# Will this change to a Trainium2 kernel pass its check?

The kernel runs 3 model parts in a row (whispe, codegen350, persimmon) on the 8 cores of one Trainium2 chip. It is written with Tile and Bass and kept as a source tree under src/, which a build step joins into one file. The check builds it, runs it in the instruction-level simulator with the race detector on, and compares the outputs with a reference. The source before the change passes.

## The change

~~~diff
--- a/src/common/arena.py
+++ b/src/common/arena.py
@@ -29,9 +29,9 @@
 D, END_D = lay(END_C, ("wu3", [128, 16, 1024], BF))
 E, END_E = lay(
     END_D,
-    ("ident", [128, 128], BF), ("ones", [128, 128], BF), ("onef", [1, 128], F32), ("sel", [128, 2, 32], BF),
-    ("quad", [128, 4, 32], F32), ("nquad", [128, 4, 32], F32), ("mask_qk", [128, 128], BF), ("mask_kq", [128, 128], BF),
-    ("swap", [128, 128], BF), ("s16", [128, 16], F32), ("s32", [128, 32], F32), ("half", [128, 1], F32), ("eps", [1, 3], F32),
+    ("ident", [128, 128], BF), ("ones", [128, 128], BF), ("sel", [128, 2, 32], BF),
+    ("quad", [128, 4, 32], F32), ("mask_qk", [128, 128], BF), ("mask_kq", [128, 128], BF),
+    ("swap", [128, 128], BF), ("s16", [128, 16], F32), ("s32", [128, 32], F32), ("half", [128, 1], F32),
     ("veca", [9, 256], BF), ("vecb", [24, 256], BF), ("cola", [128, 4, 9], F32), ("colb", [128, 4, 24], F32),
     ("bd1", [1, 1024], BF), ("bd2", [1, 1024], BF),
     ("vecq", [128, 256], BF), ("spread", [128, 128], BF), ("tableq", [128, 4, 256], BF),
@@ -47,6 +47,7 @@
 )
 E0, _ = lay(E["pe"][2], ("wide", [128, 2, 4, 128], BF))
 PRELUDE = ("s16", "s32", "veca")
+assert A3["wd3"][2] + 6 * 4096 <= A["wq1"][2]
 assert END_A3 <= END_A and END_B2 <= END_B and END_E <= TOP, (END_A3 - END_A, END_B2 - END_B, END_E - TOP)
 class Arena:
     def __init__(self, nc, stack):
--- a/src/common/consts.py
+++ b/src/common/consts.py
@@ -1,13 +1,10 @@
-from src.common.kit import ALU, AX, BF, EPS, row, rows_of
+from src.common.kit import ALU, AX, BF, row, rows_of
 def units(K):
     nc, m = K.nc, K.mem
     nc.gpsimd.memset(m.ident[:], 1.0)
     nc.gpsimd.affine_select(out=m.ident[:], in_=m.ident[:], pattern=[[-1, 128]], compare_op=ALU.is_equal, fill=0.0, base=0, channel_multiplier=1)
     nc.vector.memset(m.ones[:], 1.0)
-    nc.vector.memset(m.onef[:], 1.0)
     nc.vector.memset(m.half[:], -0.5)
-    nc.vector.memset(m.eps[:], 0.0)
-    nc.vector.memset(m.eps[0:1, 1:2], EPS)
     nc.vector.memset(m.sel[:], 0.0)
     nc.vector.tensor_reduce(out=m.s16[:], in_=m.ident[:].rearrange("k (r p) -> k p r", r=8), axis=AX.X, op=ALU.add)
     for T in range(2):
@@ -15,7 +12,6 @@
     nc.vector.tensor_reduce(out=m.s32[:], in_=m.ident[:].rearrange("k (j t) -> k t j", j=4), axis=AX.X, op=ALU.add)
     for j in range(4):
         nc.vector.tensor_scalar(out=m.quad[:, j, :], in0=m.s32[:], scalar1=0.25, scalar2=None, op0=ALU.mult)
-        nc.vector.tensor_scalar(out=m.nquad[:, j, :], in0=m.s32[:], scalar1=-0.25, scalar2=None, op0=ALU.mult)
 def masks(K):
     nc, m = K.nc, K.mem
     for mask, sign in ((m.mask_qk, 1), (m.mask_kq, -1)):
@@ -41,4 +37,7 @@
         part = m.veca[:, v:256:2] if v < 2 else m.veca[:, 128 * (v - 2) : 128 * (v - 1)]
         nc.tensor.transpose(out[:, 32 * v : 32 * v + 9], part, m.ident[0:9, 0:9])
     nc.vector.tensor_copy(out=m.cola[:], in_=out[:, 0:128].rearrange("p (v r) -> p v r", v=4)[:, :, 0:9])
+def warm(K, n, bank):
+    for _ in range(n):
+        K.pe.matmul(K.mem.bank(bank)[:, 0:128], lhsT=K.mem.ident[:], rhs=K.mem.ident[:], start=True, stop=True)
 
--- a/src/common/exchange.py
+++ b/src/common/exchange.py
@@ -2,6 +2,7 @@
 HERE, SHARED, SENT = 16, 32, 16
 def hello(K):
     K.pool.remote_sem_update_broadcast(K.sem.hello, K.sem.sent, bir_kernel_barrier=CORES)
+def wait_hello(K):
     K.pool.wait_ge(K.sem.hello, HERE)
 def _send(K, dst, src, arrival, sent, **pattern):
     K.pool.remote_dma_broadcast_einops(dst, src, remote_sem=arrival, local_sem=sent, **pattern)
--- a/src/common/quadnorm.py
+++ b/src/common/quadnorm.py
@@ -1,34 +1,32 @@
 from src.common.exchange import HERE, gather
-from src.common.kit import ALU, BF
+from src.common.kit import ALU, BF, EPS
 DV0 = 12
 def chain_bank(K, q):
     return K.mem.bank(7 if q < 3 else 6)
 def read(K, q, src):
     S, st, mv = K.sem, K.mem.stat[:, q, :], K.mem.mv[:, q, :]
     K.dve.bn_stats(out=st, in_=src).then_inc(S.dv, 1)
-    K.dve.wait_ge(S.dv, DV0 + 3 * q + 1)
+    K.dve.wait_ge(S.dv, DV0 + 4 * q + 1)
     K.dve.bn_aggr(out=mv, in_=st).then_inc(S.dv, 1)
-    K.dve.wait_ge(S.dv, DV0 + 3 * q + 2)
+    K.dve.wait_ge(S.dv, DV0 + 4 * q + 2)
     K.dve.scalar_tensor_tensor(out=mv[:, 1:2], in0=mv[:, 0:1], scalar=mv[:, 0:1], in1=mv[:, 1:2], op0=ALU.mult, op1=ALU.add).then_inc(S.cmb, 1)
 def combine(K, q):
     S, m = K.sem, K.mem
-    out = chain_bank(K, q)[:, 256:259]
-    flat = lambda t: t[:].rearrange("k j t -> k (j t)")
     K.pe.wait_ge(S.cmb, q + 1)
-    K.pe.matmul(out, lhsT=m.onef[:], rhs=m.eps[:], start=True, stop=False)
-    K.pe.matmul(out[:, 0:2], lhsT=flat(m.quad), rhs=m.mv[:, q, :], start=False, stop=False)
-    K.pe.matmul(out[:, 2:3], lhsT=flat(m.nquad), rhs=m.mv[:, q, 0:1], start=False, stop=True).then_inc(S.cmo, 1)
+    K.pe.matmul(chain_bank(K, q)[:, 256:258], lhsT=m.quad[:].rearrange("k j t -> k (j t)"), rhs=m.mv[:, q, :], start=True, stop=True).then_inc(S.cmo, 1)
 def finish(K, q, src, gain=None, bias=None):
     S, m = K.sem, K.mem
-    mom = chain_bank(K, q)[:, 256:259]
+    mom = chain_bank(K, q)[:, 256:258]
     cent, out, var, rstd = m.cent[:, q % 2, :], m.hq[:, q % 2, :], m.var[:, q : q + 1], m.rstd[:, q : q + 1]
     K.dve.wait_ge(S.cmo, q + 1)
-    K.dve.tensor_scalar(out=var, in0=mom[:, 0:1], scalar1=mom[:, 2:3], scalar2=mom[:, 1:2], op0=ALU.mult, op1=ALU.add).then_inc(S.vr, 1)
+    K.dve.tensor_scalar(out=var, in0=mom[:, 0:1], scalar1=mom[:, 0:1], scalar2=mom[:, 1:2], op0=ALU.mult, op1=ALU.subtract).then_inc(S.dv, 1)
+    K.dve.wait_ge(S.dv, DV0 + 4 * q + 3)
+    K.dve.tensor_scalar(out=var, in0=var, scalar1=-1.0, scalar2=EPS, op0=ALU.mult, op1=ALU.add).then_inc(S.vr, 1)
     K.pool.wait_ge(S.vr, q + 1)
     K.pool.tensor_tensor(out=rstd, in0=var, in1=m.half[:], op=ALU.pow).then_inc(S.pw, 1)
     if gain is not None:
         K.dve.scalar_tensor_tensor(out=cent, in0=src, scalar=mom[:, 0:1], in1=gain, op0=ALU.subtract, op1=ALU.mult).then_inc(S.dv, 1)
-        K.dve.wait_ge(S.dv, DV0 + 3 * q + 3)
+        K.dve.wait_ge(S.dv, DV0 + 4 * q + 4)
     K.dve.wait_ge(S.pw, q + 1)
     if q >= 2:
         K.dve.wait_ge(S.tq, q - 1)
--- a/src/common/stream.py
+++ b/src/common/stream.py
@@ -1,11 +1,13 @@
 from src.common.sems import RING
-def stream(K, first, loads):
+def stream(K, first, loads, depth=RING):
     ring = K.sem.ring
     for k, (dst, src, *gates) in enumerate(loads, first):
         for gate in gates:
             K.sp.wait_ge(*gate)
         if k >= RING:
             K.sp.wait_ge(ring[k % RING], 16 * (k // RING))
+        if k >= depth and depth < RING:
+            K.sp.wait_ge(ring[(k - depth) % RING], 16 * ((k - depth) // RING + 1))
         K.sp.dma_start(out=dst, in_=src).then_inc(ring[k % RING], 16)
 def landed(K, k):
     return K.sem.ring[k % RING], 16 * (k // RING + 1)
--- a/src/persimmon/config.py
+++ b/src/persimmon/config.py
@@ -3,7 +3,7 @@
 NAME = "persimmon_"
 CHUNKS, TILES, PIECES = 16, 8, 4
 BLOCK = 5
-LOADS = [*(f"wu{i}" for i in range(8)), "bd", *(f"wd{i}" for i in range(8))]
+LOADS = [*(f"wu{i}" for i in range(8)), *(f"wd{i}" for i in range(8)), "bd"]
 GROUPS_OF_WU = 2
 def load(name):
     return len(FIRST) + len(SECOND) + LOADS.index(name)
--- a/src/persimmon/loads.py
+++ b/src/persimmon/loads.py
@@ -6,7 +6,7 @@
     up = m.wu3[:].rearrange("p (g u) n -> p g u n", u=2)
     return [
         *[(up[:, g], wu[:, g]) for g in range(8)],
+        *[(m.wd3[:, k], wd[:, k], (S.q, 9) if k < 6 else (S.zp, 3)) for k in range(8)],
         (m.bd3[:], row(w("b_down")), (S.up, 12)),
-        *[(m.wd3[:, k], wd[:, k], (S.zp, 3)) for k in range(8)],
     ]
 
--- a/src/schedule.py
+++ b/src/schedule.py
@@ -7,6 +7,7 @@
 from src.codegen350 import tables
 from src.common import attention, consts, exchange, quadnorm, stream, vectors
 from src.common.exchange import HERE, SENT, SHARED
+from src.persimmon import config as third
 from src.persimmon import ffn as ffn3
 from src.persimmon import loads as loads3
 from src.persimmon import norm as norm3
@@ -23,16 +24,20 @@
 def whispe_heads(K):
     A = first.HEADS
     K.act.preload_act_table_set("natural_log_exp_and_others")
+    consts.warm(K, 44, 6)
     for b in range(3):
         for i in (2 * b, 2 * b + 1):
             norm_in.stats(K, i)
         for i in (2 * b, 2 * b + 1):
             norm_in.normalize(K, i)
             norm_in.turn(K, i)
+        if b == 0:
+            consts.warm(K, 12, 6)
         norm_in.gain(K, b)
         qkv.project(K, b)
         for x in range(3):
             qkv.keep(K, b, x)
+    exchange.hello(K)
     tables.widen(K)
     vectors.quad_tables(K)
     K.pe.wait_ge(K.sem.hev, 20)
@@ -50,19 +55,22 @@
             attention.piece(K, A, b, b, k)
             if k:
                 attention.values(K, A, b, b, k - 1)
-            if b < 2 and k in (2, 4):
-                attention.score_half(K, A, b + 1, b + 1, k // 2 - 1)
-            if b == 2 and k == 2:
+            if b < 2 and k in (1, 3):
+                attention.score_half(K, A, b + 1, b + 1, k // 2)
+            if b == 2 and k == 0:
+                quadnorm.combine(K, 0)
                 oproj.finish(K, 0)
-            if b == 2 and k == 4:
+            if b == 2 and k == 3:
                 quadnorm.turn(K, 0, 0)
+            if b and k == 4:
+                oproj.project(K, b - 1)
         attention.values(K, A, b, b, 5)
+        if b == 0:
+            exchange.wait_hello(K)
         oproj.deal_mix(K, b)
-        if b:
-            oproj.project(K, b - 1)
-            quadnorm.combine(K, b - 1)
         if b < 2:
             attention.maxima_row(K, A, b + 1, b + 1)
+    quadnorm.combine(K, 1)
 def whispe_ffn(K):
     oproj.finish(K, 1)
     quadnorm.turn(K, 1, 1)
@@ -144,6 +152,10 @@
         if m % 2:
             ffn3.relu(K, m - 1)
             ffn3.relu(K, m)
+        if m == 5:
+            for f in (3, 4):
+                K.dve.wait_ge(K.sem.r_y[f], SHARED)
+            K.dve.nop().then_inc(K.sem.got1, 1)
         if m == 2:
             out2.add(K, 0)
             out2.send(K, 0)
@@ -160,9 +172,6 @@
     for f in range(3):
         K.sp.wait_ge(S.r_y[f], SHARED)
     K.sp.nop().then_inc(S.got0, 1)
-    for f in (3, 4):
-        K.dve.wait_ge(S.r_y[f], SHARED)
-    K.dve.nop().then_inc(S.got1, 1)
     K.pool.wait_ge(S.sent, 23 * SENT)
     K.pool.wait_ge(S.sent_p0, 6 * SENT)
     K.pool.wait_ge(S.sent_p1, 4 * SENT)
@@ -170,14 +179,17 @@
         K.act.wait_ge(S.r_z[n], HERE)
     K.pool.nop().then_inc(S.fin, 1)
     K.act.nop().then_inc(S.fin, 1)
+def weights(K):
+    stream.stream(K, 0, loads1.first_loads(K))
+    stream.stream(K, first.load("vb0"), loads1.loads(K))
+    stream.stream(K, second.load("bd"), loads2.loads(K), depth=2)
+    stream.stream(K, third.load("wu0"), loads3.loads(K), depth=2)
 def layers(K):
     S, m = K.sem, K.mem
     prelude(K)
     done = {(S.got0, 1): [K.y0[:, :]], (S.got1, 1): [K.y1[:, :]], (S.fin, 2): [*(t[:] for t in m.placed), m.psum[:]]}
     with K.tc.tile_critical(name="layers", done=done):
-        exchange.hello(K)
-        every = [*loads1.loads(K), *loads2.loads(K), *loads3.loads(K)]
-        stream.stream(K, 0, every)
+        weights(K)
         whispe_heads(K)
         whispe_rounds(K)
         whispe_ffn(K)
--- a/src/whispe/loads.py
+++ b/src/whispe/loads.py
@@ -1,20 +1,24 @@
 import concourse.bass as bass
 from src.common.kit import quarter, row, rows_of
 from src.common.stream import by_chunk, chunked
+def first_loads(K):
+    m, w = K.mem, lambda n: K.ins["whispe_" + n]
+    x = lambda i: (m.x[:, i, :], w("x")[128 * i : 128 * i + 128, :])
+    return [
+        x(0), x(1),
+        (chunked(m.wq1[:]), by_chunk(w("w_q"))), (chunked(m.wk1[:]), by_chunk(w("w_k"))),
+        x(2), x(3), (chunked(m.wv1[:]), by_chunk(w("w_v"))), x(4), x(5),
+    ]
 def loads(K):
     m, w = K.mem, lambda n: K.ins["whispe_" + n]
     other = lambda n: K.ins[n]
     pid = K.sp.partition_id()
-    x = lambda i: (m.x[:, i, :], w("x")[128 * i : 128 * i + 128, :])
     mine = w("x").rearrange("(b s t) n -> s t b n", b=3, s=8)[bass.ds(pid, 1)].rearrange("o t b n -> (o t) b n")
     xq = lambda j: (m.xq[rows_of(j)], mine[:, :, quarter(j)])
     wo = w("w_o").rearrange("(s p) n -> p s n", s=8)
     wu, wd = by_chunk(w("w_up")), w("w_down").rearrange("(k p) n -> p k n", p=128)
     wide = lambda vec: vec[:].rearrange("(r c) -> r c", c=256)
     return [
-        x(0), x(1),
-        (chunked(m.wq1[:]), by_chunk(w("w_q"))), (chunked(m.wk1[:]), by_chunk(w("w_k"))),
-        x(2), x(3), (chunked(m.wv1[:]), by_chunk(w("w_v"))), x(4), x(5),
         (m.vecb[0:2], wide(w("b_up"))), (m.vecb[2:4], wide(other("codegen350_b_up"))),
         (m.vecb[4:8], wide(other("persimmon_b_up"))), (m.vecb[8:16], wide(other("persimmon_g_m"))), (m.vecb[16:24], wide(other("persimmon_b_m"))),
         *[(m.vecq[rows_of(a)][0:4], v[:].rearrange("(j c) -> j c", j=4)) for a, v in enumerate((w("g_m"), w("b_m"), other("codegen350_g_a"), other("codegen350_b_a")))],
~~~

## Review

The change edits memory placement in src/common/arena.py: onef, nquad and eps leave group E, and an assertion on wd3 and wq1 is added. Which tiles of the whole arena lie under wd3, and where do they end?

~~~text
$ cat -n src/common/arena.py | sed -n '1,80p'
1	from math import prod
2	from concourse import mybir
3	from src.common.kit import BF, F32
4	BASE, TOP = 16512, 229344
5	def lay(at, *rows):
6	    plan = {}
7	    for name, shape, dtype in rows:
8	        plan[name] = (shape, dtype, at)
9	        at += (prod(shape[1:]) * (4 if dtype == F32 else 2) + 31) // 32 * 32
10	    return plan, at
11	A, END_A = lay(
12	    BASE,
13	    ("x", [128, 6, 1024], BF), ("h1", [128, 8, 768], BF),
14	    ("wq1", [128, 8, 128], BF), ("wk1", [128, 8, 128], BF), ("wv1", [128, 8, 128], BF),
15	    ("bv1", [1, 128], BF), ("bo1", [1, 1024], BF),
16	)
17	A3, END_A3 = lay(BASE, ("wd3", [128, 8, 2048], BF))
18	B, END_B = lay(END_A, ("wo1", [128, 8, 1024], BF), ("wu1", [128, 8, 512], BF), ("wd1", [128, 4, 1024], BF))
19	B2, END_B2 = lay(
20	    END_A,
21	    ("turn_q", [128, 2, 256], BF), ("turn_1", [128, 2, 256], F32), ("turn_2", [128, 2, 256], F32), ("turn_v", [128, 256], BF),
22	    ("h3", [128, 16, 256], BF), ("relu3", [128, 4, 256], F32), ("bd3", [1, 2048], BF), ("land3", [128, 4, 8, 128], BF),
23	)
24	C, END_C = lay(
25	    END_B,
26	    ("wq2", [128, 8, 128], BF), ("wk2", [128, 8, 128], BF), ("wv2", [128, 8, 128], BF),
27	    ("wo2", [128, 1024], BF), ("wu2", [128, 8, 512], BF), ("wd2", [128, 4, 1024], BF),
28	)
29	D, END_D = lay(END_C, ("wu3", [128, 16, 1024], BF))
30	E, END_E = lay(
31	    END_D,
32	    ("ident", [128, 128], BF), ("ones", [128, 128], BF), ("onef", [1, 128], F32), ("sel", [128, 2, 32], BF),
33	    ("quad", [128, 4, 32], F32), ("nquad", [128, 4, 32], F32), ("mask_qk", [128, 128], BF), ("mask_kq", [128, 128], BF),
34	    ("swap", [128, 128], BF), ("s16", [128, 16], F32), ("s32", [128, 32], F32), ("half", [128, 1], F32), ("eps", [1, 3], F32),
35	    ("veca", [9, 256], BF), ("vecb", [24, 256], BF), ("cola", [128, 4, 9], F32), ("colb", [128, 4, 24], F32),
36	    ("bd1", [1, 1024], BF), ("bd2", [1, 1024], BF),
37	    ("vecq", [128, 256], BF), ("spread", [128, 128], BF), ("tableq", [128, 4, 256], BF),
38	    ("cos", [128, 512], BF), ("sin", [128, 512], BF), ("rcos", [128, 4, 16], BF), ("rsin", [128, 4, 16], BF),
39	    ("stat1", [128, 6, 2, 6], F32), ("mv1", [128, 6, 2], F32), ("rstd1", [128, 6], F32),
40	    ("qn", [128, 768], BF), ("kn", [128, 768], BF), ("qa", [65, 2, 768], BF), ("ka", [65, 2, 768], BF), ("v", [128, 6, 128], BF),
41	    ("mcol", [128, 2, 4], BF), ("pT", [128, 4, 2, 256], BF), ("lnsum", [128, 256], F32), ("rsum", [128, 256], F32),
42	    ("mixT", [128, 5, 256], BF), ("mixg", [128, 3, 8, 32], BF), ("xq", [128, 3, 256], BF), ("z", [128, 3, 256], F32),
43	    ("stat", [128, 6, 6], F32), ("mv", [128, 6, 2], F32), ("var", [128, 6], F32), ("rstd", [128, 6], F32),
44	    ("cent", [128, 2, 256], F32), ("hq", [128, 2, 256], BF), ("hT", [128, 6, 256], BF),
45	    ("every", [128, 3, 8, 256], BF), ("hid", [128, 2, 4, 256], BF), ("part", [128, 2, 2, 1024], BF), ("pe", [128, 3, 2, 1024], BF),
46	    ("y", [128, 5, 256], BF), ("y3", [128, 4, 128], BF),
47	)
48	E0, _ = lay(E["pe"][2], ("wide", [128, 2, 4, 128], BF))
49	PRELUDE = ("s16", "s32", "veca")
50	assert END_A3 <= END_A and END_B2 <= END_B and END_E <= TOP, (END_A3 - END_A, END_B2 - END_B, END_E - TOP)
51	class Arena:
52	    def __init__(self, nc, stack):
53	        stack.enter_context(nc.sbuf_tensor("arena", [128, TOP - BASE], mybir.dt.uint8))
54	        self.psum = stack.enter_context(nc.psum_tensor("banks", [128, 8 * 512], F32))
55	        self.placed = []
56	        for plan in (A, A3, B, B2, C, D, E, E0):
57	            for name, (shape, dtype, at) in plan.items():
58	                t = nc.alloc_sbuf_tensor_at(name, shape, dtype, offset=at)
59	                setattr(self, name, t)
60	                if name not in PRELUDE:
61	                    self.placed.append(t)
62	    def bank(self, i, n=1):
63	        return self.psum[:, 512 * i : 512 * (i + n)]
~~~

wd3 starts at BASE, and x and h1 take 12288 bytes each, so wd3 chunks 0 to 5 (6 times 4096 bytes) end where wq1 begins, over x and h1. src/persimmon/loads.py now gates those chunks on S.q at 9. Which lines name x, h1, S.q and S.zp, as increments, waits or accesses?

~~~text
$ grep -rnE '\.q\b|\bm\.x\b|mem\.x\b|\bh1\b|\.zp\b|wd3|\.up\b|\.hev\b' src
src/schedule.py:38:    K.pe.wait_ge(K.sem.hev, 20)
src/schedule.py:70:        ffn1.up(K, 0, m)
src/schedule.py:79:        ffn1.up(K, 1, m)
src/schedule.py:90:        ffn1.up(K, 2, m)
src/schedule.py:111:        ffn2.up(K, 1, m)
src/schedule.py:117:        ffn2.up(K, 0, m)
src/schedule.py:143:        ffn3.up(K, m)
src/common/arena.py:13:    ("x", [128, 6, 1024], BF), ("h1", [128, 8, 768], BF),
src/common/arena.py:17:A3, END_A3 = lay(BASE, ("wd3", [128, 8, 2048], BF))
src/common/ffn.py:11:    ins.then_inc(S.up, 1)
src/common/ffn.py:14:    K.act.wait_ge(S.up, t + 2 - t % 2)
src/whispe/norm_in.py:9:        ins = K.dve.bn_stats(out=st[:, g, :], in_=m.x[:, i, 512 * g : 512 * g + 512])
src/whispe/norm_in.py:22:    x = m.x[:, i, :]
src/whispe/norm_in.py:30:        K.pe.wait_ge(S.hev, 8)
src/whispe/norm_in.py:34:        ins = K.pe.transpose(turned(K, b)[:, c, at : at + 128], m.x[:, i, 256 * j + u : 256 * (j + 1) : 2], m.ident[:])
src/whispe/norm_in.py:44:        out, src = m.h1[:, c, block(b)], turned(K, b)[:, c, :]
src/whispe/norm_in.py:48:            K.act.activation(out=out, in_=src, func=ACT.Identity, scale=g, bias=bias).then_inc(S.hev, 1)
src/whispe/norm_in.py:51:        K.pe.wait_ge(K.sem.hev, 8 * b + c + 1)
src/whispe/norm_in.py:55:        K.pe.wait_ge(K.sem.hev, 16 + c + 1)
src/whispe/ffn.py:12:    ffn.up(K, b, m, K.mem.wu1, CHUNKS, lambda c: quadnorm.gathered(K, b, c))
src/whispe/loads.py:8:    x = lambda i: (m.x[:, i, :], w("x")[128 * i : 128 * i + 128, :])
src/whispe/qkv.py:18:            ins = K.pe.matmul(o[:, 256 * x : 256 * x + 256], lhsT=w[:, c, :], rhs=m.h1[:, c, block(b)], start=c == 0, stop=c == 7)
src/whispe/qkv.py:19:        ins.then_inc(S.q, 1)
src/whispe/qkv.py:25:            ins = K.pe.matmul(out, lhsT=m.h1[:, c, at : at + 128], rhs=m.wv1[:, c, :], start=False, stop=c == 7)
src/whispe/qkv.py:26:    ins.then_inc(S.q, 1)
src/whispe/qkv.py:29:    K.act.wait_ge(S.q, 3 * b + max(x + 1, 2))
src/whispe/oproj.py:29:    ins.then_inc(S.zp, 1)
src/whispe/oproj.py:30:    K.dve.wait_ge(S.zp, b + 1)
src/persimmon/ffn.py:16:    ffn.up(K, BLOCK, m, K.mem.wu3, CHUNKS, rhs)
src/persimmon/ffn.py:19:    K.act.wait_ge(S.up, t + 2 - t % 2)
src/persimmon/ffn.py:35:    ffn.down(K, BLOCK, n, T, [(hid(K)[:, k, :], mem.wd3[:, k, :]) for k in range(8)])
src/persimmon/loads.py:9:        (m.bd3[:], row(w("b_down")), (S.up, 12)),
src/persimmon/loads.py:10:        *[(m.wd3[:, k], wd[:, k], (S.zp, 3)) for k in range(8)],
src/codegen350/ffn.py:10:    ffn.up(K, i, m, mem.wu2, CHUNKS, lambda c: quadnorm.gathered(K, b, c))
src/codegen350/qkv.py:20:        ins.then_inc(S.q, 1)
src/codegen350/qkv.py:28:        K.act.wait_ge(S.q, Q0 + 3 * b + 2)
src/codegen350/qkv.py:30:    K.act.wait_ge(S.q, Q0 + 3 * b + 3)
~~~

src/whispe/qkv.py:19 and 26 increment S.q after the h1 reads, and the compute accesses to h1 and x stand in norm_in.py and qkv.py, with x also the target of loads in src/whispe/loads.py:8; order is still to be shown. The split stream in weights() needs indices that match the landed() waits. Where are load(), FIRST, SECOND, LOADS, RING, landed, ring and the groups of loads defined and used?

~~~text
$ grep -rnE '\bload\(|FIRST|SECOND|LOADS|RING|landed|\.ring|\bWD\b|GROUPS' src
src/common/stream.py:1:from src.common.sems import RING
src/common/stream.py:3:    ring = K.sem.ring
src/common/stream.py:7:        if k >= RING:
src/common/stream.py:8:            K.sp.wait_ge(ring[k % RING], 16 * (k // RING))
src/common/stream.py:9:        K.sp.dma_start(out=dst, in_=src).then_inc(ring[k % RING], 16)
src/common/stream.py:10:def landed(K, k):
src/common/stream.py:11:    return K.sem.ring[k % RING], 16 * (k // RING + 1)
src/common/vectors.py:2:from src.common.stream import landed
src/common/vectors.py:8:        K.pe.wait_ge(*landed(K, load(f"vq{a}")))
src/common/vectors.py:18:        K.pe.wait_ge(*landed(K, load(f"vb{i}")))
src/common/sems.py:1:RING = 8
src/common/sems.py:27:        self.ring = [tc.alloc_semaphore(f"ring{i}") for i in range(RING)]
src/whispe/config.py:5:LOADS = (
src/whispe/config.py:9:def load(name):
src/whispe/config.py:10:    return LOADS.index(name)
src/whispe/norm_in.py:2:from src.common.stream import landed
src/whispe/norm_in.py:7:    K.dve.wait_ge(*landed(K, load(f"x{i}")))
src/whispe/ffn.py:2:from src.common.stream import landed
src/whispe/ffn.py:9:            K.pe.wait_ge(*landed(K, load("wu0")))
src/whispe/ffn.py:10:            K.pe.wait_ge(*landed(K, load("wu1")))
src/whispe/ffn.py:22:        K.pe.wait_ge(*landed(K, load("wd0")))
src/whispe/ffn.py:30:            K.pe.wait_ge(*landed(K, load("wd1")))
src/whispe/qkv.py:2:from src.common.stream import landed
src/whispe/qkv.py:14:        K.pe.wait_ge(*landed(K, load(name)))
src/whispe/qkv.py:20:    K.pe.wait_ge(*landed(K, load("wv")))
src/whispe/out.py:3:from src.common.stream import landed
src/whispe/out.py:7:        K.pe.wait_ge(*landed(K, load("bd")))
src/whispe/oproj.py:5:from src.common.stream import landed
src/whispe/oproj.py:18:        K.pe.wait_ge(*landed(K, load("bo")))
src/whispe/oproj.py:20:            K.dve.wait_ge(*landed(K, load(f"xq{j}")))
src/whispe/oproj.py:26:            K.pe.wait_ge(*landed(K, load(f"wo{s // 2}")))
src/persimmon/config.py:1:from src.codegen350.config import LOADS as SECOND
src/persimmon/config.py:2:from src.whispe.config import LOADS as FIRST
src/persimmon/config.py:6:LOADS = [*(f"wu{i}" for i in range(8)), "bd", *(f"wd{i}" for i in range(8))]
src/persimmon/config.py:7:GROUPS_OF_WU = 2
src/persimmon/config.py:8:def load(name):
src/persimmon/config.py:9:    return len(FIRST) + len(SECOND) + LOADS.index(name)
src/persimmon/ffn.py:4:from src.common.stream import landed
src/persimmon/ffn.py:13:                K.pe.wait_ge(*landed(K, load(f"wu{c // 2}")))
src/persimmon/ffn.py:34:            K.pe.wait_ge(*landed(K, load(f"wd{k}")))
(61 lines in all)
~~~

The same diff edits the schedule. In src/schedule.py, what is the order of instructions around the edited hunks, and what stands between the x and h1 accesses and S.q at 9?

~~~text
$ cat -n src/schedule.py | sed -n '18,97p'
18	from src.whispe import out as out1
19	def prelude(K):
20	    consts.units(K)
21	    consts.masks(K)
22	    consts.first_vectors(K)
23	def whispe_heads(K):
24	    A = first.HEADS
25	    K.act.preload_act_table_set("natural_log_exp_and_others")
26	    for b in range(3):
27	        for i in (2 * b, 2 * b + 1):
28	            norm_in.stats(K, i)
29	        for i in (2 * b, 2 * b + 1):
30	            norm_in.normalize(K, i)
31	            norm_in.turn(K, i)
32	        norm_in.gain(K, b)
33	        qkv.project(K, b)
34	        for x in range(3):
35	            qkv.keep(K, b, x)
36	    tables.widen(K)
37	    vectors.quad_tables(K)
38	    K.pe.wait_ge(K.sem.hev, 20)
39	    K.pe.wait_ge(K.sem.hevv, 4)
40	    for T in range(2):
41	        attention.score_half(K, A, 0, 0, T)
42	    vectors.later_vectors(K)
43	    attention.maxima_row(K, A, 0, 0)
44	    tables.turn(K)
45	    K.pe.wait_ge(K.sem.aug, 12)
46	def whispe_rounds(K):
47	    A = first.HEADS
48	    for b in range(3):
49	        for k in range(6):
50	            attention.piece(K, A, b, b, k)
51	            if k:
52	                attention.values(K, A, b, b, k - 1)
53	            if b < 2 and k in (2, 4):
54	                attention.score_half(K, A, b + 1, b + 1, k // 2 - 1)
55	            if b == 2 and k == 2:
56	                oproj.finish(K, 0)
57	            if b == 2 and k == 4:
58	                quadnorm.turn(K, 0, 0)
59	        attention.values(K, A, b, b, 5)
60	        oproj.deal_mix(K, b)
61	        if b:
62	            oproj.project(K, b - 1)
63	            quadnorm.combine(K, b - 1)
64	        if b < 2:
65	            attention.maxima_row(K, A, b + 1, b + 1)
66	def whispe_ffn(K):
67	    oproj.finish(K, 1)
68	    quadnorm.turn(K, 1, 1)
69	    for m in range(4):
70	        ffn1.up(K, 0, m)
71	    oproj.project(K, 2)
72	    ffn1.down_first(K, 0)
73	    quadnorm.combine(K, 2)
74	    oproj.finish(K, 2)
75	    for n, T in ffn1.PIECES:
76	        ffn1.down(K, 0, n, T)
77	    quadnorm.turn(K, 2, 2)
78	    for m in range(4):
79	        ffn1.up(K, 1, m)
80	    out1.add(K, 0)
81	    norm2.read(K, 0)
82	    ffn1.down_first(K, 1)
83	    quadnorm.combine(K, 3)
84	    norm2.finish(K, 0)
85	    for n, T in ffn1.PIECES:
86	        ffn1.down(K, 1, n, T)
87	    quadnorm.turn(K, 3, 0)
88	    out1.send(K, 0)
89	    for m in range(4):
90	        ffn1.up(K, 2, m)
91	    out1.add(K, 1)
92	    norm2.read(K, 1)
93	    ffn1.down_first(K, 2)
94	    quadnorm.combine(K, 4)
95	    norm2.finish(K, 1)
96	    for n, T in ffn1.PIECES:
97	        ffn1.down(K, 2, n, T)
~~~

schedule.py:23-45 shows norm_in.stats, normalize, turn, gain and qkv.project per block; the load grep printed the order of persimmon's load names, but not that of whispe's and codegen350's. Hazards opened: warm's writes to bank 6 over live data; wd3 over x and h1; S.dv counts of 4 per block; bank and order changes from the earlier oproj.project and the moved combine; the ring indices; hello; the got1 wait inside the m loop. Which bank does turned() in norm_in.py use, and what orders x?

~~~text
$ cat -n src/whispe/norm_in.py | sed -n '1,64p'
1	from src.common.kit import ACT, ALU, BF, EPS, block
2	from src.common.stream import landed
3	from src.whispe.config import load
4	def stats(K, i):
5	    S, m = K.sem, K.mem
6	    st, mv, rstd = m.stat1[:, i], m.mv1[:, i, :], m.rstd1[:, i : i + 1]
7	    K.dve.wait_ge(*landed(K, load(f"x{i}")))
8	    for g in range(2):
9	        ins = K.dve.bn_stats(out=st[:, g, :], in_=m.x[:, i, 512 * g : 512 * g + 512])
10	    ins.then_inc(S.dv, 1)
11	    K.dve.wait_ge(S.dv, 2 * i + 1)
12	    K.dve.bn_aggr(out=mv, in_=st.rearrange("p g s -> p (g s)")).then_inc(S.dv, 1)
13	    K.dve.wait_ge(S.dv, 2 * i + 2)
14	    K.dve.tensor_scalar(out=rstd, in0=mv[:, 1:2], scalar1=EPS, scalar2=None, op0=ALU.add).then_inc(S.st, 1)
15	    if i >= 2:
16	        K.pool.wait_ge(S.aug, 4 * (i // 2))
17	    K.pool.wait_ge(S.st, i + 1)
18	    K.pool.tensor_tensor(out=rstd, in0=rstd, in1=m.half[:], op=ALU.pow).then_inc(S.pw1, 1)
19	def normalize(K, i):
20	    S, m = K.sem, K.mem
21	    K.dve.wait_ge(S.pw1, i + 1)
22	    x = m.x[:, i, :]
23	    K.dve.tensor_scalar(out=x, in0=x, scalar1=m.mv1[:, i, 0:1], scalar2=m.rstd1[:, i : i + 1], op0=ALU.subtract, op1=ALU.mult).then_inc(S.nrm, 1)
24	def turned(K, b):
25	    return K.mem.bank(2 * (b % 2), 2).bitcast(BF).rearrange("p (c t) -> p c t", c=8)
26	def turn(K, i):
27	    S, m, b = K.sem, K.mem, i // 2
28	    K.pe.wait_ge(S.nrm, i + 1)
29	    if b == 2 and i % 2 == 0:
30	        K.pe.wait_ge(S.hev, 8)
31	    for c in range(8):
32	        j, u = divmod(c, 2)
33	        at = 128 * (i % 2)
34	        ins = K.pe.transpose(turned(K, b)[:, c, at : at + 128], m.x[:, i, 256 * j + u : 256 * (j + 1) : 2], m.ident[:])
35	    ins.then_inc(S.tr, 1)
36	def gain(K, b):
37	    S, m = K.sem, K.mem
38	    engines = (K.act,) if b < 2 else (K.act, K.dve)
39	    for eng in engines:
40	        eng.wait_ge(S.tr, 2 * b + 2)
41	    for c in range(8):
42	        j, u = divmod(c, 2)
43	        g, bias = m.cola[:, u, j : j + 1], m.cola[:, u, 4 + j : 5 + j]
44	        out, src = m.h1[:, c, block(b)], turned(K, b)[:, c, :]
45	        if b == 2 and c >= 4:
46	            K.dve.tensor_scalar(out=out, in0=src, scalar1=g, scalar2=bias, op0=ALU.mult, op1=ALU.add).then_inc(S.hevv, 1)
47	        else:
48	            K.act.activation(out=out, in_=src, func=ACT.Identity, scale=g, bias=bias).then_inc(S.hev, 1)
49	def wait_chunk(K, b, c):
50	    if b < 2:
51	        K.pe.wait_ge(K.sem.hev, 8 * b + c + 1)
52	    elif c >= 4:
53	        K.pe.wait_ge(K.sem.hevv, c - 3)
54	    else:
55	        K.pe.wait_ge(K.sem.hev, 16 + c + 1)
~~~

norm_in.py:25 puts turned() in banks 0 to 3, away from warm's bank 6. PE's transposes wait S.nrm and so order x before S.tr. Still open is what the new oproj.project position does to the banks and tiles. Which banks, semaphores and loads do deal_mix, project and finish in oproj.py use?

~~~text
$ cat -n src/whispe/oproj.py | sed -n '1,60p'
1	from src.common import quadnorm
2	from src.common.attention import mix
3	from src.common.exchange import HERE, deal_tokens
4	from src.common.kit import ALU, quarter, rows_of
5	from src.common.stream import landed
6	from src.whispe.config import HEADS, load
7	def deal_mix(K, b):
8	    S, m = K.sem, K.mem
9	    mix(K, HEADS, b, b)
10	    K.pool.wait_ge(S.mix, b + 1)
11	    deal_tokens(K, m.mixg[:, b], m.mixT[:, b, :], S.r_mix[b])
12	def project(K, b):
13	    S, m, out = K.sem, K.mem, K.mem.bank(7)[:, 0:256]
14	    if b:
15	        K.pe.wait_ge(S.hs, b)
16	    else:
17	        K.pe.wait_ge(S.colv, 2)
18	        K.pe.wait_ge(*landed(K, load("bo")))
19	        for j in range(4):
20	            K.dve.wait_ge(*landed(K, load(f"xq{j}")))
21	    for j in range(4):
22	        K.pe.matmul(out[rows_of(j)], lhsT=m.ones[0:1, 0:32], rhs=m.bo1[0:1, quarter(j)], start=True, stop=False)
23	    K.pe.wait_ge(S.r_mix[b], HERE)
24	    for s in range(8):
25	        if b == 0 and s % 2 == 0:
26	            K.pe.wait_ge(*landed(K, load(f"wo{s // 2}")))
27	        for j in range(4):
28	            ins = K.pe.matmul(out[rows_of(j)], lhsT=m.mixg[:, b, s, :], rhs=m.wo1[:, s, quarter(j)], start=False, stop=s == 7)
29	    ins.then_inc(S.zp, 1)
30	    K.dve.wait_ge(S.zp, b + 1)
31	    K.dve.tensor_tensor(out=m.z[:, b, :], in0=out, in1=m.xq[:, b, :], op=ALU.add).then_inc(S.zc, 1)
32	    K.dve.wait_ge(S.zc, b + 1)
33	    quadnorm.read(K, b, m.z[:, b, :])
34	def finish(K, b):
35	    m = K.mem
36	    if b == 0:
37	        K.dve.wait_ge(K.sem.tq4, 2)
38	    quadnorm.finish(K, b, m.z[:, b, :], m.tableq[:, 0, :], m.tableq[:, 1, :])
~~~

Both schedule moves and the bank question run through attention. Which banks do score_half, piece, values and maxima_row in src/common/attention.py write and read, with which waits and counts?

~~~text
$ cat -n src/common/attention.py | sed -n '1,80p'
1	from dataclasses import dataclass
2	from src.common.kit import ACT, ALU, AX, BF, block, halves_first, heads
3	SCALE = 0.125
4	@dataclass(frozen=True)
5	class Attention:
6	    keys: int
7	    causal: bool
8	    piece0: dict
9	    score_banks: tuple
10	    mix_bank: int
11	    halves: bool
12	    def chunks(self, b):
13	        return min(2 * b + 2, self.keys // 128) if self.causal else self.keys // 128
14	    def first(self, b, k):
15	        return max(0, 128 * k - 256 * b) if self.causal else 0
16	def score_half(K, A, r, b, T):
17	    S, m = K.sem, K.mem
18	    q0 = 256 * b + 128 * T
19	    top = q0 + 128 if A.causal else A.keys
20	    out = [m.bank(A.score_banks[h], 2 if A.keys > 512 else 1) for h in range(2)]
21	    K.pe.wait_ge(S.mx, 4 * r + 2 * T)
22	    spans = [(k, min(top, k + 512)) for k in range(0, top, 512)]
23	    for k0, k1 in spans:
24	        for h in range(2):
25	            last = not A.causal and k1 == top
26	            ins = K.pe.matmul(out[h][:, k0:k1], lhsT=m.qn[heads(h), q0 : q0 + 128], rhs=m.kn[heads(h), k0:k1], start=True, stop=not A.causal or k1 < top)
27	            if last:
28	                ins.then_inc(S.sc, 1)
29	    if A.causal:
30	        for h in range(2):
31	            K.pe.matmul(out[h][:, q0:top], lhsT=m.ident[:], rhs=m.mask_qk[:], start=False, stop=True).then_inc(S.sc, 1)
32	    for h in range(2):
33	        K.dve.wait_ge(S.sc, 4 * r + 2 * T + h + 1)
34	        at = 2 * h + T
35	        K.dve.tensor_reduce(out=m.mcol[:, r % 2, at : at + 1], in_=out[h][:, 0:top], axis=AX.X, op=ALU.max, negate=True).then_inc(S.mx, 1)
36	def maxima_row(K, A, r, b):
37	    S, m, n = K.sem, K.mem, A.piece0[r]
38	    out = m.bank(4 + n % 2).bitcast(BF)[64:65, 0:512]
39	    K.pe.wait_ge(S.mx, 4 * r + 4)
40	    if n >= 2:
41	        K.pe.wait_ge(S.ex, n - 1)
42	    for i in range(4):
43	        ins = K.pe.transpose(out[:, 128 * i : 128 * i + 128], m.mcol[:, r % 2, i : i + 1], m.ident[:])
44	    ins.then_inc(S.mr, 1)
45	    K.act.wait_ge(S.mr, r + 1)
46	    K.act.copy(out=m.qa[64:65, :, block(b)], in_=out.rearrange("o (h q) -> o h q", h=2)).then_inc(S.mq, 1)
47	def piece(K, A, r, b, k):
48	    S, m, n, f = K.sem, K.mem, A.piece0[r] + k, A.first(b, k)
49	    bank = m.bank(4 + n % 2)
50	    if k == 0:
51	        K.pe.wait_ge(S.mq, r + 1)
52	    if n >= 2:
53	        K.pe.wait_ge(S.ex, n - 1)
54	    diagonal = A.causal and 128 * k >= 256 * b
55	    for h in range(2):
56	        at = 256 * h + f
57	        ins = K.pe.matmul(bank[:, at : 256 * h + 256], lhsT=m.ka[:, h, 128 * k : 128 * k + 128], rhs=m.qa[:, h, 256 * b + f : 256 * b + 256], start=True, stop=not diagonal)
58	        if diagonal:
59	            ins = K.pe.matmul(bank[:, at : at + 128], lhsT=m.ident[:], rhs=m.mask_kq[:], start=False, stop=True)
60	    ins.then_inc(S.s2, 1)
61	    K.act.wait_ge(S.s2, n + 1)
62	    if n >= 4:
63	        K.act.wait_ge(S.av, n - 3)
64	    both = bank.rearrange("k (h q) -> k h q", h=2)
65	    K.act.activation(out=m.pT[:, n % 4, :, f:256], in_=both[:, :, f:256], func=ACT.Exp, scale=SCALE).then_inc(S.ex, 1)
66	def values(K, A, r, b, k):
67	    S, m, n, f = K.sem, K.mem, A.piece0[r] + k, A.first(b, k)
68	    bank = m.bank(A.mix_bank)
69	    K.pe.wait_ge(S.ex, n + 1)
70	    if k == 0 and r:
71	        K.pe.wait_ge(S.mix, r)
72	    for sums in range(2):
73	        for h in range(2):
74	            l = m.ones[:, 0:64] if sums else m.v[:, k, heads(h)]
75	            ins = K.pe.matmul(
76	                bank[heads(h), 256 * sums + f : 256 * sums + 256], lhsT=l, rhs=m.pT[:, n % 4, h, f:256],
77	                start=k == 0 and not sums, stop=k == A.chunks(b) - 1, skip_group_check=True,
78	            )
79	    ins.then_inc(S.av, 1)
80	def mix(K, A, r, b):
~~~

oproj.project writes bank 7 columns 0 to 255 and, for b over 0, waits S.hs at b. attention.values accumulates in A.mix_bank over all k, so the earlier project is safe only if that is another bank. Which bank does HEADS name, and who else uses onef, nquad or a fixed bank?

~~~text
$ grep -rnE 'f"(vb|vq|xq|wo|wu|wd|x)[^"]*"|"bd"|Attention\(|\bonef\b|nquad|\beps\b|bank\([0-9]|DV0' src
src/common/arena.py:32:    ("ident", [128, 128], BF), ("ones", [128, 128], BF), ("onef", [1, 128], F32), ("sel", [128, 2, 32], BF),
src/common/arena.py:33:    ("quad", [128, 4, 32], F32), ("nquad", [128, 4, 32], F32), ("mask_qk", [128, 128], BF), ("mask_kq", [128, 128], BF),
src/common/arena.py:34:    ("swap", [128, 128], BF), ("s16", [128, 16], F32), ("s32", [128, 32], F32), ("half", [128, 1], F32), ("eps", [1, 3], F32),
src/common/consts.py:7:    nc.vector.memset(m.onef[:], 1.0)
src/common/consts.py:9:    nc.vector.memset(m.eps[:], 0.0)
src/common/consts.py:10:    nc.vector.memset(m.eps[0:1, 1:2], EPS)
src/common/consts.py:18:        nc.vector.tensor_scalar(out=m.nquad[:, j, :], in0=m.s32[:], scalar1=-0.25, scalar2=None, op0=ALU.mult)
src/common/consts.py:39:    out = K.mem.bank(7).bitcast(BF)
src/common/vectors.py:8:        K.pe.wait_ge(*landed(K, load(f"vq{a}")))
src/common/vectors.py:9:        K.pe.matmul(m.bank(4 + a)[:, 0:256], lhsT=m.spread[rows_of(a)][0:4], rhs=m.vecq[rows_of(a)][0:4], start=True, stop=True).then_inc(S.tp4, 1)
src/common/vectors.py:12:        K.act.copy(out=m.tableq[:, a : a + 2, :], in_=m.bank(4 + a, 2).rearrange("p (a c) -> p a c", a=2)[:, :, 0:256]).then_inc(S.tq4, 1)
src/common/vectors.py:15:    out = m.bank(7).bitcast(BF)
src/common/vectors.py:18:        K.pe.wait_ge(*landed(K, load(f"vb{i}")))
src/common/fold.py:4:    S, m, out = K.sem, K.mem, K.mem.bank(6)[:, 0:256]
src/common/fold.py:19:    K.dve.tensor_tensor(out=m.y[:, f, :], in0=m.bank(6)[:, 0:256], in1=residual, op=ALU.add).then_inc(S.yq, 1)
src/common/quadnorm.py:3:DV0 = 12
src/common/quadnorm.py:5:    return K.mem.bank(7 if q < 3 else 6)
src/common/quadnorm.py:9:    K.dve.wait_ge(S.dv, DV0 + 3 * q + 1)
src/common/quadnorm.py:11:    K.dve.wait_ge(S.dv, DV0 + 3 * q + 2)
src/common/quadnorm.py:18:    K.pe.matmul(out, lhsT=m.onef[:], rhs=m.eps[:], start=True, stop=False)
src/common/quadnorm.py:20:    K.pe.matmul(out[:, 2:3], lhsT=flat(m.nquad), rhs=m.mv[:, q, 0:1], start=False, stop=True).then_inc(S.cmo, 1)
src/common/quadnorm.py:31:        K.dve.wait_ge(S.dv, DV0 + 3 * q + 3)
src/common/attention.py:38:    out = m.bank(4 + n % 2).bitcast(BF)[64:65, 0:512]
src/common/attention.py:49:    bank = m.bank(4 + n % 2)
src/common/ffn.py:25:            K.mem.bank(2 + d % 4), lhsT=l[:, 128 * T : 128 * T + 128], rhs=r[:, 512 * n : 512 * n + 512],
src/common/ffn.py:36:    (K.act.copy if T == 0 else K.dve.tensor_copy)(out=dst, in_=K.mem.bank(2 + d % 4)).then_inc((S.ea, S.ev)[T], 1)
src/whispe/config.py:4:HEADS = Attention(keys=768, causal=False, piece0={0: 0, 1: 6, 2: 12}, score_banks=(0, 2), mix_bank=6, halves=False)
src/whispe/norm_in.py:7:    K.dve.wait_ge(*landed(K, load(f"x{i}")))
src/whispe/norm_in.py:25:    return K.mem.bank(2 * (b % 2), 2).bitcast(BF).rearrange("p (c t) -> p c t", c=8)
src/whispe/qkv.py:6:    return K.mem.bank(4 + b % 2)
src/whispe/qkv.py:8:    return K.mem.bank(6 + b % 2)[:, 0:256]
src/whispe/out.py:7:        K.pe.wait_ge(*landed(K, load("bd")))
src/whispe/oproj.py:13:    S, m, out = K.sem, K.mem, K.mem.bank(7)[:, 0:256]
src/whispe/oproj.py:20:            K.dve.wait_ge(*landed(K, load(f"xq{j}")))
src/whispe/oproj.py:26:            K.pe.wait_ge(*landed(K, load(f"wo{s // 2}")))
src/persimmon/config.py:6:LOADS = [*(f"wu{i}" for i in range(8)), "bd", *(f"wd{i}" for i in range(8))]
src/persimmon/ffn.py:13:                K.pe.wait_ge(*landed(K, load(f"wu{c // 2}")))
src/persimmon/ffn.py:34:            K.pe.wait_ge(*landed(K, load(f"wd{k}")))
src/persimmon/out.py:8:    S, m, out = K.sem, K.mem, K.mem.bank(6 + n % 2)[:, 0:128]
src/persimmon/out.py:12:        K.pe.wait_ge(*landed(K, load("bd")))
(49 lines in all)
~~~

src/whispe/config.py:4 gives mix_bank 6, so project's bank 7 is not the bank of attention.values, and warm's bank 6 is rewritten later by qkv; onef, nquad and eps had users only in lines the diff removes. weights() starts codegen350's loads at second.load("bd"). Which entry heads the lists in codegen350's load function and config, and in which order do the entries stand?

~~~text
$ grep -rnE '^ +\*?[\["(].*(for|"v|"x|"b|"w)|^ +"|LOADS|\(m\.|m\.wd|up_|K\.sp' src/codegen350
src/codegen350/config.py:2:from src.whispe.config import LOADS as BEFORE
src/codegen350/config.py:7:LOADS = "bd wq wk wv wo wu0 wu1 wd0 wd1".split()
src/codegen350/config.py:11:    return len(BEFORE) + LOADS.index(name)
src/codegen350/tables.py:8:    for x, (raw, name) in enumerate(((m.rcos, "rcos"), (m.rsin, "rsin"))):
src/codegen350/tables.py:9:        K.pool.memset(m.wide[:, x], 1.0 - x).then_inc(S.t2, 1)
src/codegen350/tables.py:27:    for x, table in enumerate((m.cos, m.sin)):
src/codegen350/ffn.py:24:    terms = [(mem.hid[:, b, k, :], mem.wd2[:, k, :]) for k in range(4)]
src/codegen350/loads.py:7:        (m.bd2[:], row(w("b_down"))),
src/codegen350/loads.py:8:        *[(chunked(t[:]), by_chunk(w(n))) for t, n in ((m.wq2, "w_q"), (m.wk2, "w_k"), (m.wv2, "w_v"))],
src/codegen350/loads.py:9:        (m.wo2[:], w("w_o")[:, :]),
src/codegen350/loads.py:10:        *[(chunked(m.wu2[:])[:, j : j + 2], wu[:, j : j + 2]) for j in (0, 2)],
src/codegen350/loads.py:11:        *[(m.wd2[:, k : k + 2], wd[:, k : k + 2]) for k in (0, 2)],
src/codegen350/qkv.py:15:    outs = (m.bank(2)[:, 0:256], m.bank(2)[:, 256:512], m.bank(3)[:, 0:256])
src/codegen350/qkv.py:16:    for out, w, name in zip(outs, (m.wq2, m.wk2, m.wv2), ("wq", "wk", "wv")):
src/codegen350/qkv.py:43:        K.pe.matmul(m.bank(4 + x)[:, 0:256], lhsT=m.swap[:], rhs=m.turn_q[:, x, :], start=True, stop=True).then_inc(S.sw, 1)
src/codegen350/qkv.py:50:        K.dve.tensor_tensor(out=(m.qn, m.kn)[x][:, block(b)], in0=m.turn_1[:, x, :], in1=m.turn_2[:, x, :], op=ALU.add).then_inc(S.rr, 1)
src/codegen350/qkv.py:52:    for x, (src, dst) in enumerate(((m.qn, m.qa), (m.kn, m.ka))):
~~~

The first stream of weights() ends before first.load("vb0"), whose index comes from LOADS. Which index does vb0 have in src/whispe/config.py, and do the names before it follow the nine entries of first_loads?

~~~text
$ cat -n src/whispe/config.py | sed -n '1,30p'
1	from src.common.attention import Attention
2	NAME = "whispe_"
3	BLOCKS, TILES, CHUNKS = 3, 6, 8
4	HEADS = Attention(keys=768, causal=False, piece0={0: 0, 1: 6, 2: 12}, score_banks=(0, 2), mix_bank=6, halves=False)
5	LOADS = (
6	    "x0 x1 wq wk x2 x3 wv x4 x5 vb0 vb1 vb2 vb3 vb4 vq0 vq1 vq2 vq3 "
7	    "rcos rsin xq0 xq1 xq2 xq3 bo wo0 wo1 wo2 wo3 wu0 wu1 bd wd0 wd1"
8	).split()
9	def load(name):
10	    return LOADS.index(name)
~~~

whispe config lists x0 to x5, wq, wk and wv as the first nine names and vb0 as the tenth, and bd heads the codegen350 list, so the split indices of weights() agree with the names. The got1 waits on r_y 3 and 4 now stand on DVE at m equal to 5. Where do schedule.py's later lines send those blocks, and in what order?

~~~text
$ cat -n src/schedule.py | sed -n '98,175p'
98	    quadnorm.turn(K, 4, 1)
99	    out1.send(K, 1)
100	def codegen(K):
101	    A, S = second.HEADS, K.sem
102	    for b in range(2):
103	        qkv2.project(K, b)
104	        qkv2.take(K, b)
105	        qkv2.rotate(K, b)
106	        qkv2.turn_values(K, b)
107	        if b == 0:
108	            out1.add(K, 2)
109	            out1.send(K, 2)
110	    for m in range(4):
111	        ffn2.up(K, 1, m)
112	    K.act.preload_act_table_set("natural_log_exp_and_others")
113	    qkv2.wait_heads(K)
114	    heads(K, A, 1)
115	    partial_rows(K, 1)
116	    for m in range(4):
117	        ffn2.up(K, 0, m)
118	    out2.add(K, 1)
119	    norm3.read(K)
120	    heads(K, A, 0)
121	    quadnorm.combine(K, 5)
122	    norm3.finish(K)
123	    quadnorm.turn(K, 5, 2)
124	    out2.send(K, 1)
125	    partial_rows(K, 0)
126	def heads(K, A, b):
127	    r = second.ROUND[b]
128	    for T in range(2):
129	        attention.score_half(K, A, r, b, T)
130	    attention.maxima_row(K, A, r, b)
131	    for k in range(A.chunks(b)):
132	        attention.piece(K, A, r, b, k)
133	        if k:
134	            attention.values(K, A, r, b, k - 1)
135	    attention.values(K, A, r, b, A.chunks(b) - 1)
136	    ffn2.mixed(K, b)
137	def partial_rows(K, b):
138	    for n, T in ((0, 0), (0, 1), (1, 0), (1, 1)):
139	        ffn2.down(K, b, n, T)
140	def persimmon(K):
141	    norm3.gain(K)
142	    for m in range(8):
143	        ffn3.up(K, m)
144	        if m % 2:
145	            ffn3.relu(K, m - 1)
146	            ffn3.relu(K, m)
147	        if m == 2:
148	            out2.add(K, 0)
149	            out2.send(K, 0)
150	    for n in range(4):
151	        for T in range(2):
152	            ffn3.down(K, n, T)
153	        if n:
154	            out3.add(K, n - 1)
155	            out3.send(K, n - 1)
156	    out3.add(K, 3)
157	    out3.send(K, 3)
158	def finish(K):
159	    S = K.sem
160	    for f in range(3):
161	        K.sp.wait_ge(S.r_y[f], SHARED)
162	    K.sp.nop().then_inc(S.got0, 1)
163	    for f in (3, 4):
164	        K.dve.wait_ge(S.r_y[f], SHARED)
165	    K.dve.nop().then_inc(S.got1, 1)
166	    K.pool.wait_ge(S.sent, 23 * SENT)
167	    K.pool.wait_ge(S.sent_p0, 6 * SENT)
168	    K.pool.wait_ge(S.sent_p1, 4 * SENT)
169	    for n in range(4):
170	        K.act.wait_ge(S.r_z[n], HERE)
171	    K.pool.nop().then_inc(S.fin, 1)
172	    K.act.nop().then_inc(S.fin, 1)
173	def layers(K):
174	    S, m = K.sem, K.mem
175	    prelude(K)
~~~

schedule.py calls out2.send(K, 1) at line 124 and out2.send(K, 0) at m equal to 2 (line 149), both before m equal to 5. Still open is whether each block adds exactly four S.dv increments and whether later readers of banks 6 and 7 are ordered. Which lines in src touch S.dv, S.hs, S.tq and S.mix, quadnorm.finish, r_y and the bias waits?

~~~text
$ grep -rnE 'S\.dv\b|sem\.dv|\.hs\b|\.tq\b|S\.pw\b|quadnorm\.(read|finish)\(|S\.mix\b|\.r_y|landed\(K, load\("bd|\.yq\b|\.hello' src
src/schedule.py:161:        K.sp.wait_ge(S.r_y[f], SHARED)
src/schedule.py:164:        K.dve.wait_ge(S.r_y[f], SHARED)
src/schedule.py:178:        exchange.hello(K)
src/common/fold.py:6:        K.pe.wait_ge(S.yq, f)
src/common/fold.py:7:        K.pe.wait_ge(S.hs, f + 3 if f < 3 else f + 2)
src/common/fold.py:19:    K.dve.tensor_tensor(out=m.y[:, f, :], in0=m.bank(6)[:, 0:256], in1=residual, op=ALU.add).then_inc(S.yq, 1)
src/common/fold.py:21:    K.pool.wait_ge(K.sem.yq, f + 1)
src/common/fold.py:22:    place_rows(K, dst, K.mem.y[:, f, :], K.sem.r_y[f])
src/common/quadnorm.py:8:    K.dve.bn_stats(out=st, in_=src).then_inc(S.dv, 1)
src/common/quadnorm.py:9:    K.dve.wait_ge(S.dv, DV0 + 3 * q + 1)
src/common/quadnorm.py:10:    K.dve.bn_aggr(out=mv, in_=st).then_inc(S.dv, 1)
src/common/quadnorm.py:11:    K.dve.wait_ge(S.dv, DV0 + 3 * q + 2)
src/common/quadnorm.py:28:    K.pool.tensor_tensor(out=rstd, in0=var, in1=m.half[:], op=ALU.pow).then_inc(S.pw, 1)
src/common/quadnorm.py:30:        K.dve.scalar_tensor_tensor(out=cent, in0=src, scalar=mom[:, 0:1], in1=gain, op0=ALU.subtract, op1=ALU.mult).then_inc(S.dv, 1)
src/common/quadnorm.py:31:        K.dve.wait_ge(S.dv, DV0 + 3 * q + 3)
src/common/quadnorm.py:32:    K.dve.wait_ge(S.pw, q + 1)
src/common/quadnorm.py:34:        K.dve.wait_ge(S.tq, q - 1)
src/common/quadnorm.py:45:    t.then_inc(S.tq, 1)
src/common/quadnorm.py:46:    K.act.wait_ge(S.tq, q + 1)
src/common/quadnorm.py:47:    K.act.copy(out=m.hT[:, q, :], in_=out).then_inc(S.hs, 1)
src/common/quadnorm.py:48:    K.pool.wait_ge(S.hs, q + 1)
src/common/attention.py:71:        K.pe.wait_ge(S.mix, r)
src/common/attention.py:89:    K.dve.tensor_tensor(out=halves_first(out) if A.halves else out, in0=order(bank[:, 0:256]), in1=order(m.rsum[:]), op=ALU.mult).then_inc(S.mix, 1)
src/common/exchange.py:4:    K.pool.remote_sem_update_broadcast(K.sem.hello, K.sem.sent, bir_kernel_barrier=CORES)
src/common/exchange.py:5:    K.pool.wait_ge(K.sem.hello, HERE)
src/common/sems.py:36:        self.r_y = [getattr(self, f"r_y{f}") for f in range(5)]
src/whispe/norm_in.py:10:    ins.then_inc(S.dv, 1)
src/whispe/norm_in.py:11:    K.dve.wait_ge(S.dv, 2 * i + 1)
src/whispe/norm_in.py:12:    K.dve.bn_aggr(out=mv, in_=st.rearrange("p g s -> p (g s)")).then_inc(S.dv, 1)
src/whispe/norm_in.py:13:    K.dve.wait_ge(S.dv, 2 * i + 2)
src/whispe/out.py:7:        K.pe.wait_ge(*landed(K, load("bd")))
src/whispe/oproj.py:10:    K.pool.wait_ge(S.mix, b + 1)
src/whispe/oproj.py:15:        K.pe.wait_ge(S.hs, b)
src/whispe/oproj.py:33:    quadnorm.read(K, b, m.z[:, b, :])
src/whispe/oproj.py:38:    quadnorm.finish(K, b, m.z[:, b, :], m.tableq[:, 0, :], m.tableq[:, 1, :])
src/persimmon/norm.py:6:    K.dve.wait_ge(K.sem.yq, ROWS + 1)
src/persimmon/norm.py:7:    quadnorm.read(K, 5, K.mem.y[:, ROWS, :])
src/persimmon/norm.py:10:    quadnorm.finish(K, 5, K.mem.y[:, ROWS, :])
src/persimmon/out.py:10:        K.pe.wait_ge(S.yq, 5)
src/persimmon/out.py:11:        K.pe.wait_ge(S.hs, 6)
(46 lines in all)
~~~

The grep shows S.dv used only in norm_in.py and quadnorm.py among the printed lines, with q 5 the call without gain and the last; the output was cut at 40 lines, so six lines stayed unseen, among them possibly the codegen350 norm. No opened hazard was found to fire. Does the check of the changed kernel agree?

## Verdict

1. Memory: wd3 chunks 0 to 5 cover 24576 bytes, exactly x and h1 (12288 each), before wq1. They waited S.zp 3, now S.q 9. qkv.py:19 and 26 increment after the h1 reads, three per block by the wait at 29; transposes of x come earlier on PE.
2. Loads: nine names precede vb0, codegen350's bd is first, and wd and bd swap in both persimmon lists. Depth 2 adds waits on older loads only, so it adds no cycle.
3. Banks: warm writes bank 6 while turned() has banks 0 to 3; qkv rewrites bank 6 later on PE. project uses bank 7, attention.values bank 6 and pieces 4 and 5. project(1) still waits S.hs 1, and combine waits S.cmb.
4. Earlier scores: score_half still waits S.mx 4 * r + 2 * T, after values(0) has waited S.ex.
5. Norm: finish adds one S.dv increment, so four per block with gain; block 5 has none and is last. The negated variance times -1 plus EPS equals the old value. Gain for blocks 3 and 4 was not printed; likely given, since the old counts of 3 needed it.
6. Engines: project(b-1) needs r_mix[b-1], dealt a round earlier. wait_hello precedes the first deal_mix. r_y 3 and 4 are sent by schedule.py:124 and 149, before m 5.
7. The heaviest risk, wd3 over h1, is ordered. Unread: colv's increments and tables.turn's banks, weighed as likely safe.

Forecast: passes.

## The check

~~~text
tile_stack_whispe_codegen350_persimmon.py: 32 modules, 1205 lines
Relative error of output 0 in the simulator: 3.331e-03
Relative error of output 1 in the simulator: 4.745e-03
Relative error of output 2 in the simulator: 5.641e-03
1 passed
~~~

## What the pass rests on

The check passed with output errors of 3.331e-03 to 5.641e-03, so the forecast of a pass held; it does not show which guard carries it. The S.q wait at 9 is what replaced S.zp 3 for the six wd3 chunks over x and h1. With just that gate removed, does the check report the overwrite?

The gate (S.q, 9) in src/persimmon/loads.py holds back wd3 chunks 0 to 5 until qkv.project has finished the third block, the last reading of h1, which follows the last transposes of x. These chunks occupy the 24576 bytes of x and h1. Without the gate the SP queue waits on ring semaphores of earlier loads, which say nothing of PE's reads of h1, so the DMA writes and those accesses lose their order and the race detector should name them.

~~~diff
--- a/src/persimmon/loads.py
+++ b/src/persimmon/loads.py
@@ -6,7 +6,7 @@
     up = m.wu3[:].rearrange("p (g u) n -> p g u n", u=2)
     return [
         *[(up[:, g], wu[:, g]) for g in range(8)],
-        *[(m.wd3[:, k], wd[:, k], (S.q, 9) if k < 6 else (S.zp, 3)) for k in range(8)],
+        *[(m.wd3[:, k], wd[:, k], *([] if k < 6 else [(S.zp, 3)])) for k in range(8)],
         (m.bd3[:], row(w("b_down")), (S.up, 12)),
     ]
 
~~~

The build should succeed, and the run should stop with a RaceCondition between a DMA write to wd3 and an access to x or h1, likely PE's matmul reads of h1 in qkv.project.

~~~text
tile_stack_whispe_codegen350_persimmon.py: 32 modules, 1205 lines
E   concourse.bass_interp.WorkerRaceCondition: Worker process crashed during simulation: 1 (exit code 1), 2 (exit code 1), 3 (exit code 1), 4 (exit code 1), 5 (exit code 1), 6 (exit code 1), 7 (exit code 1), 8 (exit code 1)
E   Worker 1 raised bass_rust.RaceCondition: Single-core race (core 0)
E   WRITE(timed_kernel/wd3_101) without proper synchronization with prior op READ(timed_kernel/x_94) which is DVE instruction #15, but this WRITE is only synchronized with DVE instructions through #0. The current op is SDMA packets on HWDGE queue of SP (qSPDynamicHW) engines 0,1,2,3,4,5,6,7,8,9,10,11,12,13,14,15 (#51 on engine 0).
E   Prior Instruction I-402 : DVE BNStats wait:S[ring0]>=16 out=[dt.float32@timed_kernel/stat1_143_set:[[72, 128], [1, 6]]] in=[dt.bfloat16@timed_kernel/x_94_set:[[6144, 128], [1, 512]]]  layer=timed_kernel
E   Current Instruction I-328 :  SP DMACopy wait:S[DMAHW4_88]>=16 out=[dt.bfloat16@timed_kernel/wd3_101_set:[[16384, 128], [1, 2048]]] in=[dt.bfloat16@persimmon_w_down_set:[[2048, 128], [1, 2048]]] queue=qSPDynamicHW mode=Copy oob_is_err=True cce_op=AluOpType.bypass single_packet=False ant_dge_precooked=True  update:S[ring3]+=16 layer=timed_kernel
E   Prior READ AP: PhysicalAccessPattern(ap=[[6144, 128], [1, 512]], offset=0, dtype=dt.bfloat16, dynamic_ap_info=None, memref='timed_kernel/x_94', memsetref='timed_kernel/x_94_set', shape_register=None, bass_ap=None)
E   Current WRITE AP: PhysicalAccessPattern(ap=[[16384, 128], [1, 2048]], offset=0, dtype=dt.bfloat16, dynamic_ap_info=None, memref='timed_kernel/wd3_101', memsetref='timed_kernel/wd3_101_set', shape_register=None, bass_ap=None)
E   Shadow view of prior READ:56
E   Shadow view of current WRITE:555
E   Prior Instruction Traceback:
E     File "test_sim_stack_whispe_codegen350_persimmon.py", line 1161, in test_tile_stack_whispe_codegen350_persimmon
E       _rtest()
E     File "test_sim_stack_whispe_codegen350_persimmon.py", line 867, in test_tile_stack_whispe_codegen350_persimmon
E       _ret = tile_stack_whispe_codegen350_persimmon_kernel(tc, ins, outs)
E     File "src/main.py:22, in tile_stack_whispe_codegen350_persimmon_kernel
E       schedule__layers(K)
E     File "src/schedule.py:193, in schedule__layers
E       schedule__whispe_heads(K)
E     File "src/schedule.py:30, in schedule__whispe_heads
E       whispe_norm_in__stats(K, i)
E     File "src/whispe/norm_in.py:9, in whispe_norm_in__stats
E       ins = K.dve.bn_stats(out=st[:, g, :], in_=m.x[:, i, 512 * g : 512 * g + 512])
E   Current Instruction Traceback:
E     File "test_sim_stack_whispe_codegen350_persimmon.py", line 1161, in test_tile_stack_whispe_codegen350_persimmon
E       _rtest()
E     File "test_sim_stack_whispe_codegen350_persimmon.py", line 867, in test_tile_stack_whispe_codegen350_persimmon
E       _ret = tile_stack_whispe_codegen350_persimmon_kernel(tc, ins, outs)
E     File "src/main.py:22, in tile_stack_whispe_codegen350_persimmon_kernel
E       schedule__layers(K)
E     File "src/schedule.py:192, in schedule__layers
E       schedule__weights(K)
E     File "src/schedule.py:186, in schedule__weights
E       common_stream__stream(K, persimmon_config__load("wu0"), persimmon_loads__loads(K), depth=2)
E     File "src/common/stream.py:11, in common_stream__stream
E       K.sp.dma_start(out=dst, in_=src).then_inc(ring[k % common_sems__RING], 16)
E   caused by RuntimeError: in instruction I-328: OpDebugInfo(OpDebugInfoData { op_name: None, tensorizer_id: None, filename: Some("tile_stack_whispe_codegen350_persimmon.py"), lineno: Some(271), bass_funcname: Some("common_stream__stream"), kernel_name: Some("test_tile_stack_whispe_codegen350_persimmon:timed_kernel"), 
E   (The other workers' errors are in this exception's `raised`, and on stderr.)
1 failed
~~~

## Why

In src/persimmon/loads.py, wd3 chunks 0 to 5 fill the bytes of x and h1 and wait for S.q at 9, the count that qkv.project reaches on PE with its third block. DVE's accesses to x come earlier, through S.nrm and PE's transposes. With that gate alone removed, worker 1 raised a RaceCondition: the SP queue's write to wd3 was not ordered after DVE's BNStats read of x (src/whispe/norm_in.py:9). The printed report names no access to h1, and the runs do not isolate the other edits, such as the earlier oproj.project or the S.dv counts.

The wd3 loads over x and h1 held when gated on a count that PE reaches after its reads of h1 (S.zp at 3 before the change, S.q at 9 after), and failed with no such gate on chunks 0 to 5.

Read before the verdict: src/common/arena.py:1-80, src/schedule.py:18-97, src/whispe/norm_in.py:1-64, src/whispe/oproj.py:1-60, src/common/attention.py:1-80, src/whispe/config.py:1-30, src/schedule.py:98-175.
